# Will this change to a Trainium2 kernel pass its check?

The kernel runs 3 model parts in a row (sdxl, openelm, qwen317) on the 8 cores of one Trainium2 chip. It is written with Tile and Bass and kept as a source tree under src/, which a build step joins into one file. The check builds it, runs it in the instruction-level simulator with the race detector on, and compares the outputs with a reference. The source before the change passes.

## The change

~~~diff
--- a/src/schedule.py
+++ b/src/schedule.py
@@ -12,6 +12,9 @@
     for table in (s_plan.BANKS, e_plan.BANKS, q_plan.BANKS):
         k.t.plan_banks(table)
     return Stream(k, s_loads.loads(k) | e_loads.loads(k) | q_loads.loads(k))
+def probe(k, name):
+    with k.tc.collective(replica_groups=[list(range(8))], shared_outs=[k.t[name][:]], sems=0, stream="probe") as cc:
+        cc.wait_entry_barrier(synchronizes=[])
 def run(k):
     stream = plan(k)
     with k.tc.manual_schedule():
@@ -22,8 +25,10 @@
             consts.make(s)
         qkv.run(k)
         qkv.exchange(k)
+        probe(k, "qT")
         setup.load(k)
         attn.run(k)
+        probe(k, "mixS")
         attn.exchange(k)
         stream.go("wco", "gate", "up", hold=["opR", "ckR", "cvR"])
         rows.run(k)
~~~

## Review

The change adds a function named probe to src/schedule.py and two uses of it, on qT and mixS. This read is to show what run in that file does around the two new lines.

~~~text
$ cat -n src/schedule.py | sed -n '1,60p'
1	from src.common import consts, setup
2	from src.common.order import section
3	from src.common.stream import Stream
4	from src.openelm import attn as e_attn, ffn as e_ffn, hand_over, loads as e_loads, plan as e_plan, qkv as e_qkv, tables
5	from src.qwen317 import ffn as q_ffn, intake as q_intake, loads as q_loads, plan as q_plan
6	from src.sdxl import attn, ffn, loads as s_loads, plan as s_plan, qkv, rows
7	STEPS = ["setup", "s_self", "s_ckv", "s_mix", "s_oproj", "s_cq", "s_rows", "s_ag", "s_ffn", "s_rs", "e_in", "e_kv", "e_attn", "e_ag", "e_ffn", "e_rs",
8	         "q_in", "q_ag", "q_ffn", "q_rs", "q_sum", "end"]
9	def plan(k):
10	    for table in (consts.REGIONS, s_plan.REGIONS, e_plan.REGIONS, q_plan.REGIONS):
11	        k.t.place_all(table)
12	    for table in (s_plan.BANKS, e_plan.BANKS, q_plan.BANKS):
13	        k.t.plan_banks(table)
14	    return Stream(k, s_loads.loads(k) | e_loads.loads(k) | q_loads.loads(k))
15	def run(k):
16	    stream = plan(k)
17	    with k.tc.manual_schedule():
18	        stream.go("x", "qkv")
19	        stream.go("ckv", "wo", "wcq")
20	        setup.load_first(k)
21	        with section(k, "constants") as s:
22	            consts.make(s)
23	        qkv.run(k)
24	        qkv.exchange(k)
25	        setup.load(k)
26	        attn.run(k)
27	        attn.exchange(k)
28	        stream.go("wco", "gate", "up", hold=["opR", "ckR", "cvR"])
29	        rows.run(k)
30	        ffn.gather(k)
31	        setup.burst(k, "small_tables", k.pool, tables.small_loads(k))
32	        stream.go("down", "e_qkv", "e_wo", hold=["h3Ra", "h3Rb"])
33	        ffn.run(k)
34	        ffn.exchange(k)
35	        hand_over.finish(k)
36	        stream.go("e_up", hold=["rsR"])
37	        with e_qkv.exchange(k):
38	            hand_over.run(k)
39	        stream.go("q_gate0", "q_gate1", hold=["kvR"])
40	        e_attn.run(k)
41	        e_ffn.gather(k)
42	        stream.go("e_down", "q_up0", "q_up1", hold=["e_hRa", "e_hRb"])
43	        with e_ffn.exchange(k):
44	            e_ffn.run(k)
45	        stream.go("q_down0", hold=["e_rsR"])
46	        q_intake.run(k)
47	        q_ffn.gather(k)
48	        q_intake.own_out(k)
49	        q_intake.send_out(k)
50	        stream.go("q_down1", hold=["q_hR"])
51	        hand_over.store_out(k)
52	        q_intake.store_out(k)
53	        q_ffn.run(k)
54	        q_ffn.exchange(k)
55	        q_ffn.finish(k)
~~~

The read showed the first probe landing after qkv.exchange and before setup.load, the second between attn.run and attn.exchange. This grep is to show where src/ opens collectives, names streams, waits on entry barriers, and mentions qT and mixS.

~~~text
$ grep -rnE 'collective|entry_barrier|shared_outs|"qT|"mixS|\bmixS\b|\bqT\b|exit_barrier|synchronizes' src
src/sdxl/attn.py:24:            inst = s.pe.eng.matmul(ps[:, 256 * half:256 * half + 256], t["qT"][rows, i, 128 * j:128 * j + 128], keys[rows, i, :], start=True, stop=True)
src/sdxl/attn.py:67:        self.mixes[i] = s.act.take(s.pe, self.mixed, order(t["mixS"][0:m, i, :], "m r t"), order(mp[0:m, :], "r m t"))
src/sdxl/attn.py:75:                inst = s.pe.eng.matmul(ps[:, 0:width], t["mixS"][0:rows, i, 128 * m:128 * m + 128], t["s_wo"][0:rows, i, a:a + width], start=i == 0, stop=i == 2)
src/sdxl/attn.py:112:        s.finished(s.pe, "qT", "kTo", "kTr", "vo", "vr", "P", "PT", "ident", "mixS", "s_wo", "memT", "s_wckv")
src/sdxl/attn.py:113:        s.finished(s.act, "P", "PT", "mixS", "st2")
src/sdxl/plan.py:45:    ("qT", 187392, [128, 3, 256], BF16, "s_self", "s_self"),
src/sdxl/plan.py:52:    ("mixS", 52480, [128, 3, 256], BF16, "s_self", "s_self"),
src/sdxl/qkv.py:36:            project("q", i, m, HALF, lambda kk: t["s_wq"][:, kk, cols], hT, (dve, act)[i % 2], t["qT"][0:m, i, :], SCALE)
src/sdxl/qkv.py:39:        s.finished(act, "qT", "hT", "st1", "vecs0", "epsc", "memT", *k.pair)
src/sdxl/qkv.py:40:        s.finished(dve, "qT", "hT", "st1", "vecs0", "x0", "x1", "xn0", "xn1", *k.pair)
src/common/outputs.py:10:    with k.tc.collective(replica_groups=ALL, shared_outs=[dst[:] for dst, _ in pairs], sems=len(pairs), stream=name) as cc:
src/common/outputs.py:16:                cc.wait_entry_barrier(synchronizes=[])
src/common/exchange.py:8:    cc.wait_inc(recv, inc, acquire=acquire, block_collective=block)
src/common/exchange.py:10:    with k.tc.collective(replica_groups=ALL, shared_outs=acquire, sems=1) as cc:
src/common/exchange.py:13:    with k.tc.collective(replica_groups=ALL, shared_outs=[ap for _, acquire in groups for ap in acquire], sems=len(groups)) as cc:
src/common/exchange.py:18:    with k.tc.collective(replica_groups=ALL, shared_outs=acquire, sems=1) as cc:
src/common/exchange.py:23:        with k.tc.collective(replica_groups=ALL, shared_outs=[dst for dst, _ in pairs], sems=len(pairs)) as cc:
src/common/exchange.py:26:                cc.wait_inc(recv, count, acquire=[dst], block_collective=True)
src/common/exchange.py:38:    with k.tc.collective(replica_groups=ALL, shared_outs=[dst[:] for dst, _ in pairs], sems=len(pairs), stream=name) as cc:
~~~

The read of src/schedule.py did not show how the library treats a collective with no semaphores and an empty synchronizes list. This grep is to show where lib/concourse defines the collective and its entry barrier.

~~~text
$ grep -rnE 'def collective|wait_entry_barrier|entry_barrier|synchronizes' lib/concourse
(library or docs, not printed)
~~~

The src/ grep listed five collectives in src/common/exchange.py and one in src/common/outputs.py, and the lib/ grep pointed to lib/concourse/tile.py lines 2027, 2110 and 2266 for the slot rules and the definition. What does the definition do with sems=0 and stream?

~~~text
$ cat -n lib/concourse/tile.py | sed -n '2266,2345p'
(library or docs, not printed)
~~~

Lines 2266 to 2345 showed that collectives may not nest, that sems=0 is provided for, and that a distinct stream on the same groups adds a set of barrier semaphores. What do the next lines do with the barrier's increments?

~~~text
$ cat -n lib/concourse/tile.py | sed -n '2345,2424p'
(library or docs, not printed)
~~~

The lines up to 2424 showed barrier semaphores reused by later blocks of one stream, with an alternating option for bodies whose transfers do not tie all cores, and a refusal hook kept per token. How are signals ordered?

~~~text
$ cat -n lib/concourse/tile.py | sed -n '2422,2501p'
(library or docs, not printed)
~~~

Lines 2478 to 2492 showed the first signal issued on gpsimd at high priority, with the shared APs as its release (none on HBM pairs) and wait_slots as its wait_collective_sems; the refusal itself was not shown. What do the existing exchanges send, take and await around the two probes, and on what token stream?

~~~text
$ cat -n src/common/exchange.py | sed -n '1,60p'
1	from contextlib import contextmanager
2	from src.common.peers import arms, route
3	ALL = [list(range(8))]
4	def issue(cc, recv, sends, acquire, block=False):
5	    inc = 0
6	    for dst, src, kind, pattern, sizes in sends:
7	        inc += cc.remote_dma_broadcast_einops(dst, src, remote_sem=recv, sizes=sizes or None, **{kind: pattern})
8	    cc.wait_inc(recv, inc, acquire=acquire, block_collective=block)
9	def send(k, sends, acquire, block=False):
10	    with k.tc.collective(replica_groups=ALL, shared_outs=acquire, sems=1) as cc:
11	        issue(cc, *cc.sems, sends, acquire, block)
12	def send_groups(k, groups):
13	    with k.tc.collective(replica_groups=ALL, shared_outs=[ap for _, acquire in groups for ap in acquire], sems=len(groups)) as cc:
14	        for recv, (sends, acquire) in zip(cc.sems, groups):
15	            issue(cc, recv, sends, acquire)
16	@contextmanager
17	def around(k, sends, acquire):
18	    with k.tc.collective(replica_groups=ALL, shared_outs=acquire, sems=1) as cc:
19	        yield
20	        issue(cc, *cc.sems, sends, acquire)
21	def all_gather(k, pairs, block=False, apart=False):
22	    if apart:
23	        with k.tc.collective(replica_groups=ALL, shared_outs=[dst for dst, _ in pairs], sems=len(pairs)) as cc:
24	            counts = [cc.remote_dma_broadcast_einops(dst, src, remote_sem=recv, repeat="R p f -> S p R f") for recv, (dst, src) in zip(cc.sems, pairs)]
25	            for recv, count, (dst, _) in zip(cc.sems, counts, pairs):
26	                cc.wait_inc(recv, count, acquire=[dst], block_collective=True)
27	        return
28	    send(k, [(dst, src, "repeat", "R p f -> S p R f", {}) for dst, src in pairs], [dst for dst, _ in pairs], block)
29	def sums_to_owners(dst, tiles, parts):
30	    rows = 16 * parts
31	    return [(dst[rows * m:rows * m + rows].rearrange_multi_partition("(c t) r f -> c t r f", c=parts), src[:], "rearrange",
32	             "R (S t) (c f) -> S c t R f", dict(c=parts)) for m, src in enumerate(tiles)]
33	def scatter_sums(k, dst, tiles, parts):
34	    send(k, sums_to_owners(dst, tiles, parts), [dst[:]])
35	def scatter_around(k, dst, tiles, parts):
36	    return around(k, sums_to_owners(dst, tiles, parts), [dst[:]])
37	def to_sibling(k, name, pairs):
38	    with k.tc.collective(replica_groups=ALL, shared_outs=[dst[:] for dst, _ in pairs], sems=len(pairs), stream=name) as cc:
39	        for rank, arm in arms(k):
40	            keywords, engines = route(arm, rank, rank ^ 1)
41	            for recv, (dst, src) in zip(cc.sems, pairs):
42	                cc.remote_dma(dst[:], src[:], remote_sem=recv, **keywords)
43	            for recv, (dst, _) in zip(cc.sems, pairs):
44	                cc.wait_inc(recv, engines, acquire=[dst[:]])
~~~

The exchanges there take sems and await arrivals, and to_sibling sends only to rank ^ 1 on a named stream. The hazards are reused probe barrier counts without a body, mixS or qT released at the wrong time, Pool blocked, and nesting. How many barrier steps do eight ranks take?

~~~text
$ cat -n lib/concourse/tile.py | sed -n '120,175p'
(library or docs, not printed)
~~~

Lines 145 and 146 showed one 8-core signal step, and both probes name the same groups and stream, so they count on one semaphore; whether their signals are ordered depends on what ties the cores between them. Does attn.run hold a collective, and what does attn.exchange use?

~~~text
$ cat -n src/sdxl/attn.py | sed -n '82,140p'
82	def run(k):
83	    with section(k, "attn") as s:
84	        make_pairs(s)
85	        heads, source = Heads(s), cross_kv.Products(s)
86	        heads.scores(0)
87	        heads.scores(1)
88	        warm(s, 8, "attn")
89	        heads.normalize(0)
90	        for u in range(2, 10):
91	            heads.scores(u)
92	            if u < 4:
93	                warm(s, 1 + u % 2, "attn")
94	            source.go((0, 0, 0, 0, 3, 3, 2, 3, 3, 2)[u])
95	            heads.normalize(u - 1)
96	            heads.turn(u - 2)
97	            if u == 6:
98	                heads.mix(0)
99	        heads.normalize(9)
100	        put = source.take()
101	        warm(s, 3, "attn")
102	        heads.turn(8)
103	        heads.mix(1)
104	        heads.turn(9)
105	        s.pe.wait(s.act, max(put, heads.exp[9]))
106	        heads.project(0, (0,))
107	        heads.mix(2)
108	        s.ready(s.act, heads.mixes[2], k.pair[2])
109	        heads.project(0, (1,))
110	        heads.project(0, (2,))
111	        heads.project(1, (0, 1, 2))
112	        s.finished(s.pe, "qT", "kTo", "kTr", "vo", "vr", "P", "PT", "ident", "mixS", "s_wo", "memT", "s_wckv")
113	        s.finished(s.act, "P", "PT", "mixS", "st2")
114	        s.finished(s.dve, "P", "PT", "st2")
115	def exchange(k):
116	    t = k.t
117	    send_groups(k, [(sums_to_owners(t["opR"], [t["opS0"], t["opS1"]], 2), [t["opR"][:]]), cross_kv.sends(k)])
~~~

attn.run, lines 82 to 114, opens no collective itself and finishes qT on pe at 112 and mixS on pe and act at 112 and 113; attn.exchange uses send_groups. Which calls in src/ open collectives, and where are setup and section?

~~~text
$ grep -rnE 'exchange\.|to_sibling\(|all_gather\(|send_groups\(|\bsend\(|scatter_(sums|around)\(|import .*(exchange|to_sibling|all_gather)|def (load|load_first|burst|section|finished|ready|exchange|__getitem__|place_all|retire|free)\b|tc\.(If|critical|manual|collective)' src
src/sdxl/attn.py:115:def exchange(k):
src/sdxl/attn.py:117:    send_groups(k, [(sums_to_owners(t["opR"], [t["opS0"], t["opS1"]], 2), [t["opR"][:]]), cross_kv.sends(k)])
src/sdxl/ffn.py:3:from src.common.exchange import all_gather, scatter_sums
src/sdxl/ffn.py:51:    all_gather(k, [(t["h3Ra"][:], src[:, 0:half]), (t["h3Rb"][:], src[:, half:])], apart=True)
src/sdxl/ffn.py:52:def exchange(k):
src/sdxl/ffn.py:53:    scatter_sums(k, k.t["rsR"], [k.t[f"rsS{m}"] for m in range(4)], 2)
src/sdxl/qkv.py:1:from src.common.exchange import to_sibling
src/sdxl/qkv.py:41:def exchange(k):
src/sdxl/qkv.py:43:    to_sibling(k, "siblings", [(t["kTr"], t["kTo"]), (t["vr"], t["vo"])])
src/qwen317/ffn.py:4:from src.common.exchange import all_gather, send
src/qwen317/ffn.py:57:    all_gather(k, [(t["q_hR"][:], t["q_hS"][:].rearrange("p a n -> p (a n)"))], block=True)
src/qwen317/ffn.py:67:def exchange(k):
src/qwen317/ffn.py:70:    send(k, [(rows(n), t[f"q_rsS{n}"][:], "rearrange", "R (S t) f -> S t R f", {}) for n in range(4)], [t["q_rsR"][:]])
src/qwen317/ffn.py:90:    send(k, [(t["y2R"][:], t["y2"][:], "repeat", "R (q t) f -> S (R t) q f", dict(q=4))], [t["y2R"][:]])
src/schedule.py:17:    with k.tc.manual_schedule():
src/common/outputs.py:10:    with k.tc.collective(replica_groups=ALL, shared_outs=[dst[:] for dst, _ in pairs], sems=len(pairs), stream=name) as cc:
src/common/arena.py:39:    def place_all(self, table):
src/common/arena.py:42:    def __getitem__(self, name):
src/common/order.py:33:    def ready(self, lane, n, *tensors):
src/common/order.py:35:    def finished(self, lane, *tensors):
src/common/order.py:41:def section(k, name):
src/common/setup.py:11:def burst(k, name, eng, loads):
src/common/setup.py:17:def load_first(k):
src/common/setup.py:19:def load(k):
src/common/exchange.py:9:def send(k, sends, acquire, block=False):
src/common/exchange.py:10:    with k.tc.collective(replica_groups=ALL, shared_outs=acquire, sems=1) as cc:
src/common/exchange.py:12:def send_groups(k, groups):
src/common/exchange.py:13:    with k.tc.collective(replica_groups=ALL, shared_outs=[ap for _, acquire in groups for ap in acquire], sems=len(groups)) as cc:
src/common/exchange.py:18:    with k.tc.collective(replica_groups=ALL, shared_outs=acquire, sems=1) as cc:
src/common/exchange.py:21:def all_gather(k, pairs, block=False, apart=False):
src/common/exchange.py:23:        with k.tc.collective(replica_groups=ALL, shared_outs=[dst for dst, _ in pairs], sems=len(pairs)) as cc:
src/common/exchange.py:28:    send(k, [(dst, src, "repeat", "R p f -> S p R f", {}) for dst, src in pairs], [dst for dst, _ in pairs], block)
src/common/exchange.py:33:def scatter_sums(k, dst, tiles, parts):
src/common/exchange.py:34:    send(k, sums_to_owners(dst, tiles, parts), [dst[:]])
src/common/exchange.py:35:def scatter_around(k, dst, tiles, parts):
src/common/exchange.py:37:def to_sibling(k, name, pairs):
src/common/exchange.py:38:    with k.tc.collective(replica_groups=ALL, shared_outs=[dst[:] for dst, _ in pairs], sems=len(pairs), stream=name) as cc:
src/openelm/ffn.py:2:from src.common.exchange import all_gather, scatter_around
src/openelm/ffn.py:43:    all_gather(k, [(t["e_hRa"][:], src[:, 0:half]), (t["e_hRb"][:], src[:, half:])], apart=True)
src/openelm/ffn.py:44:def exchange(k):
(43 lines in all)
~~~

The listing, short of its last 3 lines, put to_sibling at src/sdxl/qkv.py line 43, setup in src/common/setup.py and section in src/common/order.py, without bodies. It pointed to src/common/arena.py line 42. How is mixS or qT placed?

~~~text
$ cat -n src/common/arena.py | sed -n '1,75p'
1	from concourse import mybir
2	F32, BF16 = mybir.dt.float32, mybir.dt.bfloat16
3	SLAB = 212480
4	SIZE = {F32: 4, BF16: 2}
5	class Arena:
6	    def __init__(self, nc, steps):
7	        self.nc, self.steps, self.regions, self.at, self.uses = nc, steps, [], {}, {}
8	        slab = nc.alloc_sbuf_tensor("arena", [128, SLAB // 4], F32)
9	        self.base = nc.lookup_mloc(slab).addr
10	        self.pair = [nc.alloc_psum_tensor(f"pair{i}", [128, 2, 512], F32) for i in range(4)]
11	    def plan_banks(self, table):
12	        for stage, uses in table.items():
13	            holder = {}
14	            for use, banks, leaving in uses:
15	                for q in banks:
16	                    assert holder.get(q, use) in (use, *leaving), f"{stage}: {use} takes bank {q} of {holder[q]}"
17	                    holder[q] = use
18	            self.uses[stage] = {use: banks for use, banks, _ in uses}
19	    def banks(self, stage, use):
20	        return [self.pair[q // 2][:, q % 2, :] for q in self.uses[stage][use]]
21	    def bank(self, stage, use, i=0):
22	        return self.banks(stage, use)[i]
23	    def pair_of(self, stage, use, i=0):
24	        a, b = self.uses[stage][use][2 * i:2 * i + 2]
25	        assert a % 2 == 0 and b == a + 1
26	        return self.pair[a // 2]
27	    def place(self, name, offset, shape, dtype, first, last):
28	        size = SIZE[dtype]
29	        for n in shape[1:]:
30	            size *= n
31	        a, b = self.steps.index(first), self.steps.index(last)
32	        assert a <= b and name not in self.at, f"{name}: {first} comes after {last}, or a name used twice"
33	        assert offset % 32 == 0 and offset + size <= SLAB, f"{name}: [{offset}, {offset + size}) does not fit"
34	        for other, lo, hi, c, d in self.regions:
35	            clash = offset < hi and lo < offset + size and a <= d and c <= b
36	            assert not clash, f"{name} and {other} share bytes while both are live"
37	        self.regions.append((name, offset, offset + size, a, b))
38	        self.at[name] = self.nc.alloc_sbuf_tensor_at(name, list(shape), dtype, offset=self.base + offset)
39	    def place_all(self, table):
40	        for row in table:
41	            self.place(*row)
42	    def __getitem__(self, name):
43	        return self.at[name]
~~~

Lines 27 to 43 showed fixed placements checked by step, and a lookup returns the tensor without side effects. The open point is the probe's barrier count: does the library refuse, or the simulator report, a barrier signal that arrives before an earlier wait on the same semaphore is done?

~~~text
$ grep -rnE '[Ss]emaphore race|SemaphoreRace|semaphore_race|alternate_barrier_sems|not tie|ties? every|bir_kernel_barrier.*race|different increments|monotonic.*race' lib/concourse
(library or docs, not printed)
~~~

The grep showed a SemaphoreRace class in lib/concourse/race_detector.pyi line 42 and no refusal of a stream that leaves alternate_barrier_sems off; it did not show the detector's rule. The remaining question is how the changed kernel ends in the check.

## Verdict

1. The change adds two collectives with sems=0 and stream "probe", before setup.load and before attn.exchange. Neither body sends anything.
2. Before it, these points had no entry barrier. The neighbours were to_sibling (src/sdxl/qkv.py 43, stream "siblings") and send_groups (src/sdxl/attn.py 117, default stream).
3. Counts: lib/concourse/tile.py 145-146 gives eight ranks one 8-core signal step. Lines 2338-2341 give the stream its own semaphores, and 2417-2421 alternate sets only with alternate_barrier_sems, which the probes leave off. Both barriers therefore count on one semaphore.
4. Ties: a core past the first probe has heard all signals, but another core may still wait. attn.run (lines 82-114) opens no collective; the openings are in src/common/exchange.py and src/common/outputs.py. to_sibling reaches rank ^ 1 alone, and precedes the first probe. The bodies of setup.load and cross_kv were not read. The second signal of a fast core can thus stand in for the first signal of a late one. Lines 2363-2364 ask for alternation in such a case.
5. Memory: arena.py 42-43 returns fixed tensors. The probe transfers nothing, so bytes stay as they were.
6. Nesting (2284) does not arise, since to_sibling closes its block. A cycle of waits through section and Pool stays open, as src/common/order.py was not read; it is likely absent.
7. The weightiest risk is step 4: a semaphore race, likely reported by the detector, whose rule was not read.

Forecast: semaphore race.

## The check

~~~text
tile_stack_sdxl_openelm_qwen317.py: 41 modules, 1611 lines
E   concourse.bass_interp.WorkerRaceCondition: Worker process crashed during simulation: 1 (exit code 1), 2 (exit code 1), 6 (exit code 1)
E   Worker 1 raised bass_rust.SemaphoreRace: core 3 (I-1840) increments semaphore 254:monotonic_254 from 18 to 20 and is ordered neither after Pool (I-4035)'s wait for it >= 16 nor after core 3 (I-1529) (incremented it to 2), core 5 (I-1529) (incremented it to 4), core 2 (I-1529) (incremented it to 6), core 4 (I-1529) (incremented it to 8), core 6 (I-1529) (incremented it to 10), core 7 (I-1529) (incremented it to 12), core 1 (I-1529) (incremented it to 14), core 0 (I-1529) (incremented it to 16), which that wait counted: on hardware it may land first and be what that wait saw instead.
E   (The other workers' errors are in this exception's `raised`, and on stderr.)
1 failed
~~~

## Finding the cause

The check raised SemaphoreRace on monotonic_254: core 3's increment from 18 to 20 is unordered with Pool's wait for 16. The earlier grep pointed to lib/concourse/tile.py lines 1857 to 1917 for the sets. How do stream and alternate_barrier_sems pick the semaphores?

~~~text
$ cat -n lib/concourse/tile.py | sed -n '1852,1930p'
(library or docs, not printed)
~~~

Lines 1861 to 1863 and 1890 to 1892 showed that alternation, with no entry given, asks for two sets of barrier semaphores under one key, here one semaphore each, and that a new stream gives its own key. Where does the library hand out those semaphores?

~~~text
$ grep -rnE '_get_or_alloc_barrier_monotonic_sems|_alternate_barrier_turns|SETS_IN_TURN|_alloc_monotonic|def .*monotonic' lib/concourse
(library or docs, not printed)
~~~

The grep pointed to lib/concourse/bass.py lines 1708 to 1774 for growth and lookup of the barrier semaphores, and to bacc.py 322 for the fit. Do lines 1700 to 1779 set a limit, or an order of allocation that two sets for probe would break?

~~~text
$ cat -n lib/concourse/bass.py | sed -n '1700,1779p'
(library or docs, not printed)
~~~

Lines 1720 to 1727 grow a key's list at first use, and showed no limit on two sets; no order of allocation that forbids them appeared, while bacc.py 322 was not opened. Does the probe stream pass once its two barriers count on different semaphores?

The check reports SemaphoreRace on monotonic_254: core 3's I-1840 raises it from 18 to 20 and is unordered with Pool's I-4035 waiting for 16, which counts the eight I-1529 increments of 2. The two uses of probe in src/schedule.py, for qT and mixS, open collectives with the same groups and stream "probe", so lib/concourse/tile.py lines 1890 to 1892 and 145 to 146 give both barriers one semaphore. Their bodies send nothing, and attn.run opens no collective. Hence a core past the first barrier can signal the second while a peer still waits at the first. The source of the fault is the added collective line, which leaves alternate_barrier_sems off; lines 2417 to 2421 would give the two uses separate semaphores.

~~~diff
--- a/src/schedule.py
+++ b/src/schedule.py
@@ -13,7 +13,7 @@
         k.t.plan_banks(table)
     return Stream(k, s_loads.loads(k) | e_loads.loads(k) | q_loads.loads(k))
 def probe(k, name):
-    with k.tc.collective(replica_groups=[list(range(8))], shared_outs=[k.t[name][:]], sems=0, stream="probe") as cc:
+    with k.tc.collective(replica_groups=[list(range(8))], shared_outs=[k.t[name][:]], sems=0, stream="probe", alternate_barrier_sems=True) as cc:
         cc.wait_entry_barrier(synchronizes=[])
 def run(k):
     stream = plan(k)
~~~

The race on the probe semaphore should go, since the qT barrier takes the first set and the mixS barrier the second, each used once. The check likely passes; the remaining risk is another fault hidden behind the first report.

~~~text
tile_stack_sdxl_openelm_qwen317.py: 41 modules, 1611 lines
Relative error of output 0 in the simulator: 4.892e-03
Relative error of output 1 in the simulator: 6.229e-03
Relative error of output 2 in the simulator: 7.330e-03
1 passed
~~~

## Why

Both uses of probe in src/schedule.py, on qT and mixS, opened a collective on stream "probe" whose body sent nothing, and both barriers counted on one semaphore. The check raised SemaphoreRace on monotonic_254: core 3's I-1840, raising it from 18 to 20, was ordered neither after Pool's I-4035 wait for >= 16 nor after the eight I-1529 increments which that wait counted, so on hardware it may land first and be counted instead. The message names no stream; the next run bears out that the semaphore was the probes': alternate_barrier_sems=True on that collective was the sole edit, both probes stayed, and the check passed. The runs do not test other cures.

In these runs, two barriers whose bodies sent nothing failed while counting on one semaphore, and held when each counted on its own.

Read before the verdict: src/schedule.py:1-60, lib/concourse/tile.py:2266-2345, lib/concourse/tile.py:2345-2424, lib/concourse/tile.py:2422-2501, src/common/exchange.py:1-60, lib/concourse/tile.py:120-175, src/sdxl/attn.py:82-140, src/common/arena.py:1-75.
